# Will this change to a Trainium2 kernel pass its check?

The kernel runs 3 model parts in a row (gemma, jetmoe, whisper) on the 8 cores of one Trainium2 chip. It is written with Tile and Bass and kept as a source tree under src/, which a build step joins into one file. The check builds it, runs it in the instruction-level simulator with the race detector on, and compares the outputs with a reference. The source before the change passes.

## The change

~~~diff
--- a/src/schedule.py
+++ b/src/schedule.py
@@ -18,10 +18,12 @@
 from src.whisper.config import D as D_WHISPER
 from src.whisper.loads import load_first, load_third, second_loads
 from src.whisper.order import (
-    background, before_x, first_norm, first_residual, first_swap, mix, mlp_half as whisper_mlp, queries, scores, second_residual,
+    background, before_x, first_norm, first_residual, mix, mlp_half as whisper_mlp, queries, scores, second_residual,
     self_attention, spread_vectors,
 )
-from src.whisper.plan import open_exchange, place_first, place_late, place_middle, place_small, place_x
+from src.whisper.plan import (
+    open_exchange, open_first_exchange, place_first, place_late, place_middle, place_small, place_x,
+)
 def early_pieces(j, end, after=None):
     first = len(j.ring.slots)
     add_slots(j, end)
@@ -98,6 +100,7 @@
         hand_on(j, i)
     last_products(j, second_loads(w))
     place_small(w)
+    open_first_exchange(w)
     first_norm(w, banks)
     last_rows(j)
     load_third(w)
@@ -106,7 +109,6 @@
     collect_first(j)
     background(w)
 def whisper(j, w):
-    first_swap(w)
     self_attention(w, lambda: last_sums(j))
     end(j)
     place_late(w)
--- a/src/whisper/order.py
+++ b/src/whisper/order.py
@@ -38,13 +38,12 @@
     project_qkv(k, 1)
     out()
     evacuate_qk(k)
+    swap_c(k)
     project_qkv(k, 2)
     evacuate_v(k)
-def first_swap(k):
-    swap_c(k)
-    k.bg.run("T00 T01")
 def self_attention(k, meanwhile):
     run = k.bg.run
+    run("T00 T01")
     self_transposes(k)
     self_scores(k, 0)
     self_scores(k, 1)
@@ -56,29 +55,31 @@
     k.warm(1, 0)
     self_mix_o(k)
     gather_mix_o(k)
+    run("T20")
     self_transposes_c(k)
     self_scores(k, 2)
-    meanwhile()
+    run("T21")
     self_softmax(k, 2)
-    run("k_bias K00 K01 T20")
+    run("T30")
     self_mix_transpose(k, (2,))
     k.warm(1, 4)
     self_mix_c(k)
     gather_mix_c(k)
+    meanwhile()
     row_tables(k)
     clear_middle_head(k)
-    run("K10 K11 T21")
+    run("k_bias K00 K01 K10 K11 T31")
     k.stream.behind(k.middle[0], k.last)
 def first_residual(k):
     run = k.bg.run
     run("M0 own K20")
     k.res1 = residual(k, "residual", k.xb, 4, 0, "res1")
-    o_projection(k, lambda: run("K21 T30"), lambda: run("T31"))
+    o_projection(k, lambda: run("K21"), lambda: run("K30"))
     k.stream.behind(k.middle[1], k.sums_sent)
 def queries(k):
     bg = k.bg
-    bg.run("norms K30")
-    bg.run("T40 K31")
+    bg.run("norms K31")
+    bg.run("T40")
     fold_cq(k)
     bg.loads += k.late
     bg.run("T41 M2")
--- a/src/whisper/plan.py
+++ b/src/whisper/plan.py
@@ -62,6 +62,9 @@
     k.sel = m.tile("small", "sel", [120, 2, P])
     k.tok = m.tile("small", "tok", [120, 2, T])
     k.tokC = m.tile("small", "tokC", [120, TC])
+    k.qkc_in = m.tile("small", "qkc_in", [T, 2, 32])
+def open_first_exchange(k):
+    k.ex_first = k.net.open([k.qkc_in], sends=1, lanes=1)
 def place_late(k):
     m = k.map
     k.PT = m.tile("late1", "PT", [P, 12, 240])
@@ -89,7 +92,6 @@
     k.kcr = m.tile("kv", "kcr", [P, HF])
     k.vr = m.tile("kv", "vr", [P, NF, 192])
     k.vo = m.tile("kv", "vo", [P, NF, P])
-    k.qkc_in = m.tile("land", "qkc_in", [T, 2, 32])
     k.cqc = m.tile("land", "cqc", [T, 64])
     k.MO = m.tile("land", "MO", [P, N_CORES, T])
     k.MC = m.tile("land", "MC", [P, 2, T])
@@ -99,6 +101,6 @@
     k.ST1, k.ST2 = (m.tile("land", n, [T, N_CORES, 2], F32) for n in ("ST1", "ST2"))
     k.Y3 = m.tile("land", "Y3", [P, NK * T])
     k.OUT = m.tile("land", "OUT", [T, N_CORES, CW])
-    k.landing = [k.qkc_in, k.cqc, k.MO, k.MC, k.X1, k.kx, k.kcr, k.vr, k.vo, k.CO, k.CM, k.X2, k.ST1, k.ST2, k.Y3]
-    k.ex = k.net.open([*k.landing, k.OUT], sends=19, lanes=1, ledger=True)
+    k.landing = [k.cqc, k.MO, k.MC, k.X1, k.kx, k.kcr, k.vr, k.vo, k.CO, k.CM, k.X2, k.ST1, k.ST2, k.Y3]
+    k.ex = k.net.open([*k.landing, k.OUT], sends=18, lanes=1, ledger=True)
 
--- a/src/whisper/self_attn.py
+++ b/src/whisper/self_attn.py
@@ -58,5 +58,5 @@
     def moves(par):
         at = (128, 0)[par]
         return [(1, [(k.qkc_in[:, n, :], k.qk[:, n, at : at + 32])]) for n in range(2)]
-    k.ex.swap(moves).wait()
+    k.ex_first.swap(moves).wait()
 
~~~

## Review

The change moves the first exchange of whisper from the start of whisper into first_norm and gives it a tile in the small region. This listing is to show which files src/ holds.

~~~text
$ wc -l src/*
     1 src/NAME
   206 src/build.py
    52 src/common/arena.py
    25 src/common/constants.py
    32 src/common/context.py
   115 src/common/exchange.py
    15 src/common/handover.py
    50 src/common/matmul.py
    59 src/common/norms.py
    48 src/common/order.py
   153 src/common/plan.py
    24 src/common/registers.py
    56 src/common/ring.py
    36 src/common/spread.py
    19 src/common/steps.py
    73 src/common/stream.py
    25 src/common/topology.py
    22 src/common/types.py
    43 src/gemma/attention.py
    29 src/gemma/config.py
    28 src/gemma/down.py
    55 src/gemma/loads.py
    47 src/gemma/mlp.py
    44 src/gemma/oproj.py
   109 src/gemma/order_attention.py
    86 src/gemma/order_mlp.py
    77 src/gemma/plan.py
    74 src/gemma/qkv.py
    71 src/jetmoe/combine.py
    63 src/jetmoe/config.py
    54 src/jetmoe/dispatch.py
   123 src/jetmoe/down.py
    30 src/jetmoe/loads.py
   118 src/jetmoe/order.py
    95 src/jetmoe/overflow.py
    68 src/jetmoe/plan.py
    79 src/jetmoe/route.py
    85 src/jetmoe/routed.py
    61 src/jetmoe/shared.py
    17 src/main.py
   128 src/schedule.py
    59 src/whisper/columns.py
    25 src/whisper/config.py
   111 src/whisper/cross_attn.py
    92 src/whisper/cross_kv.py
    30 src/whisper/layer_norm.py
    38 src/whisper/loads.py
   103 src/whisper/mlp.py
   143 src/whisper/order.py
   103 src/whisper/plan.py
    72 src/whisper/prologue.py
    61 src/whisper/self_attn.py
  3432 total
~~~

The change edits src/whisper/plan.py, where tiles are placed. Which tiles does the small region hold, and how many bytes does each take there?

~~~text
$ cat -n src/whisper/plan.py | sed -n '1,80p'
1	from src.common.arena import Space
2	from src.common.types import F32, N_CORES, P
3	from src.whisper.config import CW, D, HF, NF, NK, NM, T, TC, UP
4	def place_x(k):
5	    k.x_landing = k.map.tile("x", "x", [P, D])
6	    k.x = k.x_landing[0:T, :]
7	def place_first(k):
8	    m: Space = k.map
9	    k.w_qkv = [m.tile("load1", "w_" + n, [P, NK, CW]) for n in "qkv"]
10	    k.w_ck = [m.tile("load1", f"w_ck{n}", [P, 5, 320]) for n in range(2)]
11	    k.b_qkv = m.tile("load1", "b_qkv", [1, 3, CW])
12	    k.b_ck = m.tile("load1", "b_ck", [1, 320])
13	    k.rowsO = m.tile("load1", "rowsO", [3, CW])
14	    k.b_cq = m.tile("load1", "b_cq", [1, CW])
15	    k.mem = [m.tile("load2", f"mem{f}", [P, D]) for f in range(4)]
16	    k.b_cv = m.tile("load2", "b_cv", [1, 320])
17	    k.w_oO = m.tile("load3", "w_oO", [P, N_CORES, CW])
18	    k.w_oC = m.tile("load3", "w_oC", [P, 2, CW])
19	    k.rowsA = m.tile("load3", "rowsA", [2, D])
20	    k.rowsB = m.tile("load3", "rowsB", [4, D])
21	    k.b_qkvb = m.tile("keep", "b_qkvb", [T, 3, CW])
22	    k.lnA = m.tile("keep", "lnA", [P, NK, 2], F32)
23	    k.lnB = m.tile("keep", "lnB", [P, NK, 4])
24	    k.mask = m.tile("keep", "mask", [T, T])
25	    k.second = m.tile("keep", "second", [1, 2])
26	    k.eps = m.tile("keep", "eps", [P, 1], F32)
27	    k.QA, k.QB, k.QC = (m.tile("keep", n, [P, 120]) for n in ("QA", "QB", "QC"))
28	    k.every16 = m.tile("keep", "every16", [P, 16])
29	    k.b_ckf = m.tile("keep", "b_ckf", [P, 3], F32)
30	    k.b_cvb = m.tile("keep", "b_cvb", [P, 320])
31	    k.own = m.tile("keep", "own", [80, 2, 7], F32)
32	    k.xb = m.tile("keep", "xb", [80, 2, T], F32)
33	    k.upGB = m.tile("keep", "upGB", [P, NM, 2], F32)
34	    k.xn = m.tile("temp", "xn", [T, D])
35	    k.qk = m.tile("temp", "qk", [T, 2, CW])
36	    k.v = m.tile("temp", "v", [T, CW])
37	def place_middle(k):
38	    m = k.map
39	    k.mem += [m.tile("w_mid", f"mem{f}", [P, D]) for f in (4, 5)]
40	    k.w_cq = m.tile("w_mid", "w_cq", [P, NK, CW])
41	    k.w_cv = [m.tile("w_mid", f"w_cv{n}", [P, 5, 320]) for n in range(2)]
42	    k.w_coO = m.tile("w_mid", "w_coO", [P, N_CORES, CW])
43	    k.w_up = m.tile("w_up", "w_up", [P, NK, UP])
44	    k.w_coC = m.tile("w_up", "w_coC", [64, 4, CW])
45	    k.b_up = m.tile("w_up", "b_up", [1, UP])
46	    k.w_down = m.tile("w_down", "w_down", [P, NM, D])
47	    k.P = [m.tile(region, f"P{j}", [120, 2 * HF]) for j, region in enumerate(("w_up", "w_down"))]
48	    k.memT = m.tile("memT", "memT", [P, NK, HF])
49	    k.kn = m.tile("kv", "kn", [P, 2 * HF])
50	    k.vn = m.tile("kv", "vn", [P, NF, 320])
51	    k.kco = m.tile("kv", "kco", [P, HF])
52	def place_small(k):
53	    m = k.map
54	    k.hT = m.tile("small", "hT", [P, NK, T])
55	    k.sP = m.tile("small", "sP", [T, 3, T])
56	    k.qkT = m.tile("small", "qkT", [P, 2, T])
57	    k.qkcT = m.tile("small", "qkcT", [64, 2, T])
58	    k.sPT = [m.tile("small", f"sPT{n}", [T, 2 - n, T]) for n in range(2)]
59	    k.mixO = m.tile("small", "mixO", [P, T])
60	    k.mixC = m.tile("small", "mixC", [32, T])
61	    k.s_mx, k.s_nm, k.s_sum, k.s_rl = (m.tile("small", "s_" + n, [T, 3], F32) for n in ("mx", "nm", "sum", "rl"))
62	    k.sel = m.tile("small", "sel", [120, 2, P])
63	    k.tok = m.tile("small", "tok", [120, 2, T])
64	    k.tokC = m.tile("small", "tokC", [120, TC])
65	def place_late(k):
66	    m = k.map
67	    k.PT = m.tile("late1", "PT", [P, 12, 240])
68	    k.cq_rows = m.tile("late1", "cq_rows", [2, 2, CW])
69	    k.row_of = m.tile("late1", "row_of", [2, 2, T])
70	    k.cq_gb = m.tile("late1", "cq_gb", [T, 2, CW], F32)
71	    k.cq = m.tile("late1", "cq", [T, CW])
72	    k.c_mx, k.c_nm, k.c_rl = (m.tile("late1", n, [120, 2], F32) for n in ("c_mx", "c_nm", "c_rl"))
73	    k.c_sum = m.tile("late1", "c_sum", [120, 3], F32)
74	    k.c_R = m.tile("late1", "c_R", [120, 2, T])
75	    k.c_RC = m.tile("late1", "c_RC", [120, TC])
76	    k.norm = m.tile("late1", "norm", [P, T + TC], F32)
77	    k.cmixO = m.tile("late1", "cmixO", [P, T])
78	    k.cmixC = m.tile("late1", "cmixC", [64, TC])
79	    k.res3 = m.tile("late1", "res3", [T, CW], F32)
80	    k.spread3 = m.tile("late2", "spread3", [P, 2, T], F32)
~~~

The change edits src/whisper/order.py. In what order do the transposes, swaps and background pieces run there before the change?

~~~text
$ cat -n src/whisper/order.py | sed -n '1,80p'
1	from src.common.order import Background, look_back
2	from src.common.spread import feature_columns
3	from src.whisper.columns import co_projection, o_projection, residual
4	from src.whisper.config import CW, NK, T
5	from src.whisper.cross_attn import (
6	    cross_mix, cross_norm, cross_out, cross_q, cross_q_tiles, cross_qc_tile, cross_scores, cross_softmax,
7	    cross_spread, cross_transpose, fold_cq, spread_cq, swap_cq,
8	)
9	from src.whisper.cross_kv import kv_units, reads, swap_k, swap_v
10	from src.whisper.layer_norm import ln1_normalize, ln1_transpose
11	from src.whisper.loads import late_loads, middle_loads
12	from src.whisper.mlp import (
13	    down, exchange_partials, final_residual, fold_up, fold_up_columns, gather_output, mlp, reduce_columns, store,
14	)
15	from src.whisper.prologue import clear_middle_head, constants, core_registers, qkv_bias, residual_columns, row_tables
16	from src.whisper.self_attn import (
17	    evacuate_qk, evacuate_v, gather_mix_c, gather_mix_o, project_qkv, self_mix_c, self_mix_o, self_mix_transpose,
18	    self_scores, self_softmax, self_transposes, self_transposes_c, swap_c,
19	)
20	def before_x(k):
21	    k.nc.scalar.preload_act_table_set("natural_log_exp_and_others")
22	    constants(k)
23	    core_registers(k)
24	def spread_vectors(k, banks):
25	    a, b = (bank[:] for bank in banks)
26	    feature_columns(k, k.rowsA, k.lnA, a[:, 0 : 2 * NK].rearrange("p (a n) -> p a n", n=2))()
27	    qkv_bias(k, b[0:T, 0 : 3 * CW].rearrange("t (n c) -> t n c", n=3))
28	def background(k):
29	    k.bg = Background(k, kv_units(k), reads)
30	    k.late = late_loads(k)
31	    k.middle = middle_loads(k)
32	def first_norm(k, banks):
33	    k.warm(6, 0)
34	    ln1_normalize(k)
35	    ln1_transpose(k, banks)
36	    out = residual_columns(k)
37	    project_qkv(k, 0)
38	    project_qkv(k, 1)
39	    out()
40	    evacuate_qk(k)
41	    project_qkv(k, 2)
42	    evacuate_v(k)
43	def first_swap(k):
44	    swap_c(k)
45	    k.bg.run("T00 T01")
46	def self_attention(k, meanwhile):
47	    run = k.bg.run
48	    self_transposes(k)
49	    self_scores(k, 0)
50	    self_scores(k, 1)
51	    run("T10 T11")
52	    k.warm(2, 0)
53	    self_softmax(k, 0)
54	    self_softmax(k, 1)
55	    self_mix_transpose(k, (0, 1))
56	    k.warm(1, 0)
57	    self_mix_o(k)
58	    gather_mix_o(k)
59	    self_transposes_c(k)
60	    self_scores(k, 2)
61	    meanwhile()
62	    self_softmax(k, 2)
63	    run("k_bias K00 K01 T20")
64	    self_mix_transpose(k, (2,))
65	    k.warm(1, 4)
66	    self_mix_c(k)
67	    gather_mix_c(k)
68	    row_tables(k)
69	    clear_middle_head(k)
70	    run("K10 K11 T21")
71	    k.stream.behind(k.middle[0], k.last)
72	def first_residual(k):
73	    run = k.bg.run
74	    run("M0 own K20")
75	    k.res1 = residual(k, "residual", k.xb, 4, 0, "res1")
76	    o_projection(k, lambda: run("K21 T30"), lambda: run("T31"))
77	    k.stream.behind(k.middle[1], k.sums_sent)
78	def queries(k):
79	    bg = k.bg
80	    bg.run("norms K30")
~~~

Before the change the small region holds eleven lines of tiles. The change also edits src/schedule.py in its order of steps. Which steps lie between first_norm and whisper there, and where does open_exchange stand against place_small?

~~~text
$ cat -n src/schedule.py | sed -n '78,128p'
78	    j.map.free("keep", "temp")
79	    place_x(w)
80	    gate_projection(j, w.x_landing)
81	    load_ring(j, RING, None)
82	    up_projection(j)
83	def jetmoe_to_whisper(j, w):
84	    def hand_on(k, i):
85	        cols = batch_columns(i)
86	        n = min(cols.stop, D_WHISPER) - cols.start
87	        if n > 0:
88	            to_everyone(k.ex, w.x_landing, slice(cols.start, cols.start + n), k.near[i][0:OWN:TB, 0, 0:n])
89	    rows(j)
90	    place_first(w)
91	    load_first(w)
92	    w.warm = Warm(w, j.warm.zeros)
93	    before_x(w)
94	    banks = [j.bank[b] for b in j.map.banks("turned")[1]]
95	    spread_vectors(w, banks)
96	    for i in range(LAST):
97	        sum_batch(j, i)
98	        hand_on(j, i)
99	    last_products(j, second_loads(w))
100	    place_small(w)
101	    first_norm(w, banks)
102	    last_rows(j)
103	    load_third(w)
104	    place_middle(w)
105	    open_exchange(w)
106	    collect_first(j)
107	    background(w)
108	def whisper(j, w):
109	    first_swap(w)
110	    self_attention(w, lambda: last_sums(j))
111	    end(j)
112	    place_late(w)
113	    first_residual(w)
114	    store(j, 0)
115	    queries(w)
116	    settle(j)
117	    scores(w)
118	    store(j, 1)
119	    store(j, 2)
120	    mix(w)
121	    second_residual(w)
122	    whisper_mlp(w)
123	def run_program(g, j, w):
124	    gemma(g, j)
125	    gemma_to_jetmoe(g, j)
126	    jetmoe(g, j, w)
127	    jetmoe_to_whisper(j, w)
128	    whisper(j, w)
~~~

The change adds qkc_in to the small region. What places a region, what are the sizes of the regions, and who lies there before?

~~~text
$ cat -n src/common/plan.py | sed -n '1,80p'
1	SBUF_BYTES = 212_832
2	BANK_BYTES = 2048
3	N_BANKS = 8
4	def _stack(base, sizes):
5	    spans = {}
6	    for name, size in sizes.items():
7	        spans[name] = (base, size)
8	        base += size
9	    return spans
10	def _end(spans, name):
11	    return sum(spans[name])
12	_GEMMA = _stack(
13	    0,
14	    {
15	        "hid0": 18432,
16	        "hid1": 18432,
17	        "hid2": 18432,
18	        "hid3": 18432,
19	        "wo": 9216,
20	        "h2": 18432,
21	        "wr": 9216,
22	        "w0": 24576,
23	        "w1": 24576,
24	        "w2": 24576,
25	        "work": 22400,
26	        "keep": 4288,
27	        "gates": 256,
28	    },
29	)
30	_ALL = {"const": (_end(_GEMMA, "gates"), 1568)}
31	_GEMMA["w1_down"] = (_GEMMA["w1"][0], 8064)
32	_GEMMA["rows"] = (_GEMMA["w2"][0], 18432)
33	_GEMMA["mine"] = (_end(_GEMMA, "rows"), 4736)
34	def _slots(*places):
35	    spans = [(_GEMMA[name][0] + offset + 8192 * i, 8192) for name, offset, count in places for i in range(count)]
36	    return {f"slot{i}": span for i, span in enumerate(spans)}
37	_JETMOE = {
38	    **_slots(("w1", 8064, 2), ("wr", 0, 1), ("hid0", 0, 2), ("hid1", 0, 2), ("hid2", 0, 2), ("hid3", 0, 2)),
39	    "shared": (_GEMMA["work"][0], 16896),
40	    "early": (_GEMMA["work"][0] + 16896, 5504),
41	    "gates": _GEMMA["gates"],
42	    "route": (_GEMMA["h2"][0], 4512),
43	    "hidden": (_GEMMA["h2"][0], 3200),
44	    "zeros": (_GEMMA["wr"][0] + 8192, 1024),
45	    "hs_all": (_GEMMA["hid3"][0] + 16384, 11264),
46	    "arrive": (_GEMMA["h2"][0], 8192),
47	    "near": (_GEMMA["h2"][0] + 8192, 10240),
48	    "xT": (_GEMMA["w0"][0], 16384),
49	    "routed": (_GEMMA["w0"][0], 16384),
50	    "rows": (_GEMMA["w0"][0] + 16384, 16256),
51	    "sg": (_GEMMA["rows"][0], 14784),
52	    "temp": (_GEMMA["mine"][0], 3584),
53	    "keep": _GEMMA["keep"],
54	    "send": (_GEMMA["work"][0], 8192),
55	    "dense_a": (_GEMMA["hid3"][0] + 16384, 11264),
56	    "dense_b": (_GEMMA["rows"][0], 11264),
57	    "dense_w": (_GEMMA["h2"][0], 18432),
58	}
59	def _on(name, offset, size):
60	    return (_JETMOE[name][0] + offset, size)
61	_WHISPER = {
62	    "x": (_end(_JETMOE, "temp"), 2560),
63	    "load1": _on("sg", 0, 18432),
64	    "load2": _on("hs_all", 0, 11264),
65	    "load3": _on("shared", 8192, 8704),
66	    "keep": _on("keep", 0, 4288),
67	    "temp": _on("temp", 0, 3584),
68	    "w_mid": _on("slot5", 0, 18432),
69	    "w_up": _on("slot7", 0, 18432),
70	    "w_down": _on("slot3", 0, 18432),
71	    "memT": _on("slot9", 0, 16384),
72	    "kv": _on("routed", 0, 16384),
73	    "land": _on("slot0", 0, 16384),
74	    "small": _on("slot2", 0, 8192),
75	    "residual": _on("early", 0, 5504),
76	    "late1": _on("rows", 0, 12288),
77	    "residual2": _on("rows", 12288, 3968),
78	    "late2": _on("arrive", 0, 8192),
79	}
80	PLAN = {"all": _ALL, "gemma": _GEMMA, "jetmoe": _JETMOE, "whisper": _WHISPER}
~~~

Tiles are placed through Space in src/common/arena.py. How does it compute offsets and wait for the tiles that held the bytes before?

~~~text
$ cat -n src/common/arena.py | sed -n '1,52p'
1	from src.common.plan import BANKS, BANK_BYTES, N_BANKS, PLAN, SBUF_BYTES
2	from src.common.types import BF16, F32, I32
3	_BYTES = {BF16: 2, F32: 4, I32: 4}
4	_ALIGN = 32
5	def bytes_of(shape, dtype):
6	    size = _BYTES[dtype]
7	    for n in shape[1:]:
8	        size *= n
9	    return -(-size // _ALIGN) * _ALIGN
10	class Arena:
11	    def __init__(self, sbuf, psum):
12	        self.sbuf, self.psum = sbuf, psum
13	        self.claims = {}
14	        self.names = set()
15	        self.bank_tiles = 0
16	    def claim(self, layer, region):
17	        key = layer, region
18	        if key not in self.claims:
19	            start, size = PLAN[layer][region]
20	            assert start % _ALIGN == 0 and start + size <= SBUF_BYTES, key
21	            for other, (lo, hi, _) in self.claims.items():
22	                assert start + size <= lo or hi <= start, f"{key} lies on {other}, which is not free"
23	            self.claims[key] = [start, start + size, 0]
24	        return self.claims[key]
25	    def tile(self, layer, region, name, shape, dtype):
26	        claim, size = self.claim(layer, region), bytes_of(shape, dtype)
27	        start, end, used = claim
28	        assert start + used + size <= end, f"{layer} {region}: no room for {name}, {used} + {size} of {end - start}"
29	        assert (layer, name) not in self.names, f"two tiles of {layer} are named {name}"
30	        self.names.add((layer, name))
31	        claim[2] += size
32	        return self.sbuf.tile(list(shape), dtype, name=f"{layer}_{name}", offset=start + used)
33	    def bank(self, layer, bank, shape, dtype, name):
34	        assert 0 <= bank and bank + -(-bytes_of(shape, dtype) // BANK_BYTES) <= N_BANKS
35	        self.bank_tiles += 1
36	        return self.psum.tile(list(shape), dtype, name=f"{layer}_{name}_{self.bank_tiles}", offset=bank * BANK_BYTES)
37	class Space:
38	    def __init__(self, arena, layer):
39	        self.arena, self.layer = arena, layer
40	    def tile(self, region, name, shape, dtype=BF16):
41	        return self.arena.tile(self.layer, region, name, shape, dtype)
42	    def tiles(self, region, specs):
43	        return {name: self.tile(region, name, *spec) for name, *spec in specs}
44	    def free(self, *regions):
45	        for region in regions:
46	            del self.arena.claims[self.layer, region]
47	    def banks(self, what):
48	        return BANKS[self.layer][what]
49	    def bank(self, what, shape, dtype=F32, turn=0):
50	        bank = BANKS[self.layer].get(what, what)
51	        bank = bank[turn % len(bank)] if isinstance(bank, tuple) else bank
52	        return self.arena.bank(self.layer, bank, shape, dtype, what)
~~~

The small region lies on slot2 with 8192 bytes, the land region on slot0 with 16384, and Space never itself waits in the lines read. Not read are the PSUM banks. Which banks does each layer hold?

~~~text
$ cat -n src/common/plan.py | sed -n '80,153p'
80	PLAN = {"all": _ALL, "gemma": _GEMMA, "jetmoe": _JETMOE, "whisper": _WHISPER}
81	BANKS = {
82	    "gemma": {
83	        "xT": (0, 1, 6),
84	        "k": 2,
85	        "v": 3,
86	        "q": (4, 5),
87	        "rot": 7,
88	        "scores": 6,
89	        "pT": 1,
90	        "mix": 7,
91	        "g_a2": 0,
92	        "g_m2": 2,
93	        "y": (2, 3),
94	        "row_y": 1,
95	        "row_x": 7,
96	        "row_z": 0,
97	        "sum_y": 0,
98	        "sum_x": 6,
99	        "sum_z": 0,
100	        "x1T": 0,
101	        "r2": 6,
102	        "w_gate": (4, 2),
103	        "w_up": (5, 3),
104	        "w_gate_section": (0, 2, 4),
105	        "w_up_section": (1, 3, 5),
106	        "y2": (6, 7),
107	    },
108	    "jetmoe": {
109	        "route": 5,
110	        "weigh": 4,
111	        "all": tuple(range(N_BANKS)),
112	        "x_turned": (6, 0),
113	        "shared": (0, 0, 6, 0),
114	        "shared_turned": (6, 7),
115	        "shared_rows": (6, 7),
116	        "gathered": (1, 2, 3, 4, 5, 7),
117	        "dense": (1, 2, 3, 6),
118	        "cut": ({"vector": 0, "scalar": 1}, {"vector": 2, "scalar": 3}, {"vector": 4}, {"scalar": 5}),
119	        "turned": ((6, 7), (6, 7), (6, 7), (6, 7)),
120	        "sums": ({"vector": 0, "scalar": 1}, {"vector": 2, "scalar": 3}, {"vector": 2}, {"scalar": 3}),
121	    },
122	    "whisper": {
123	        "x_own": 1,
124	        "qk": 0,
125	        "v": 1,
126	        "qkT": 5,
127	        "qkcT": 7,
128	        "self_scores": (6, 5, 7),
129	        "self_pT": 6,
130	        "self_mix": 5,
131	        "memT": (0, 1),
132	        "kv": (2, 3, 4),
133	        "kv_last": (6, 7),
134	        "columns": (5, 6),
135	        "gram": 7,
136	        "cq_rows": 0,
137	        "cq_gb": 5,
138	        "cq": 7,
139	        "cqT": 7,
140	        "cqcT": 5,
141	        "cross_scores": (0, 3),
142	        "cross_pT": (0, 1, 3, 4),
143	        "norm": 0,
144	        "cross_mix": (2, 5),
145	        "up_rows": (0, 1),
146	        "upgb": 4,
147	        "x2T": 7,
148	        "up": (0, 1, 2, 3, 4),
149	        "spread3": 6,
150	        "down": (7, 5, 0),
151	        "reduce": 4,
152	    },
153	}
~~~

Steps last_rows, collect_first, last_sums, end and settle of jetmoe now follow the swap, and last_products stands before place_small. Which frees of slots do they carry?

~~~text
$ cat -n src/jetmoe/order.py | sed -n '40,118p'
40	    overflow_counts(k, held)
41	    owned_positions(k)
42	    weigh_rows(k)
43	def fourth_part(k):
44	    overflow_flag(k)
45	    weigh_turn(k)
46	    load_window_starts(k)
47	def begin_start(k):
48	    k.map.free("route")
49	    place_start(k)
50	    k.squares, k.hs = [], []
51	def turn_half(k, b, h, between=lambda: None):
52	    transpose_tile(k, b, h)
53	    between()
54	    evacuate_tile(k, b, h)
55	def gather(k, b):
56	    sum_squares(k, b)
57	    gather_tile(k, b)
58	def shared_tile(k, b, scaled=False):
59	    shared_products(k, b)
60	    if not scaled:
61	        norm_scale(k, b)
62	    k.hs.append(shared_activate(k, b))
63	def last_tiles(k):
64	    last = TB - 1
65	    k.tc.mark_branch_hint_location("dense", "LikelyTaken", engines=FETCHING)
66	    norm_scale(k, last - 1)
67	    gather(k, last)
68	    for h in range(2):
69	        turn_half(k, last, h)
70	    norm_scale(k, last)
71	    slot_scales_prepare(k, 0, last)
72	    slot_scales_prepare(k, last, TB)
73	    shared_tile(k, last - 1, scaled=True)
74	    slot_scales(k)
75	    evacuate_gathered(k, (ND - 1, *range(0, 4)))
76	    shared_products(k, last)
77	    evacuate_gathered(k, range(4, BLOCKS_BEFORE))
78	    for b in range(last):
79	        shared_turn(k, b, k.hs[b])
80	    keep_own_rows(k)
81	def fall_back(k):
82	    with k.tc.If(k.overflows > 0, label="dense"):
83	        dense(k)
84	def gate_projection(k, *hand_over):
85	    place_experts(k)
86	    k.p = Pipeline(k)
87	    open_exchange(k, *hand_over)
88	    gate_section(k, k.p)
89	def up_projection(k):
90	    arrivals = shared_gather(k)
91	    place_routed(k)
92	    up_section(k, k.p)
93	    for arrival in arrivals:
94	        arrival.wait()
95	    place_send(k)
96	def rows(k):
97	    down_section(k, k.p)
98	    k.map.free("sg", "hs_all")
99	    shared_rows_exchange(k)
100	    k.arrivals = [send_rows(k, i) for i in range(LAST)]
101	def last_products(k, beside):
102	    last_products_section(k, k.p, beside)
103	    k.map.free(*(f"slot{i}" for i in range(RING)))
104	def last_rows(k):
105	    last_windows_section(k, k.p)
106	    k.map.free("routed")
107	    k.arrivals.append(send_rows(k, LAST))
108	def collect_first(k):
109	    for i in range(LAST):
110	        collect(k, i)
111	def last_sums(k):
112	    sum_batch(k, LAST)
113	    collect(k, LAST)
114	def end(k):
115	    k.map.free("rows", "early", "arrive")
116	def settle(k):
117	    k.ex.settle()
118	    k.ex.settle_root()
~~~

Not shown is Background, whose run takes the reordered names. How does it run the units, and when is a unit's evacuation traced?

~~~text
$ cat -n src/common/order.py | sed -n '1,48p'
1	from concourse import mybir
2	from src.common.types import P
3	def run(steps, count=None):
4	    while count is None or count > 0:
5	        try:
6	            next(steps)
7	        except StopIteration:
8	            return
9	        if count is not None:
10	            count -= 1
11	def start_after(tc, what, earlier, reason="keep bulk loads out of the exchange's way"):
12	    data = mybir.DependencyInfo(mybir.DependencyClass.Sync, mybir.DependencyReason.DATA)
13	    tc.add_manual_dep(what, earlier.ins.name, data, reason=reason)
14	def ignore(tc, later, earlier, reason):
15	    for one in earlier:
16	        tc.declare_no_dep(later.ins, one.ins, reason=reason)
17	def look_back(nc, tiles):
18	    nc.sync.keepalive_nop([nc.sync.lower_ap(tile[:]) for tile in tiles])
19	WIDTH = 512
20	def make_zeros(k, region):
21	    zeros = k.map.tile(region, "zeros", [P, WIDTH])
22	    k.nc.vector.memset(zeros[:], 0.0)
23	    return zeros
24	class Warm:
25	    def __init__(self, k, zeros, place=None):
26	        self.k, self.zeros = k, zeros
27	        self.place = place or (lambda bank: k.map.bank(bank, [P, WIDTH]))
28	    def __call__(self, count, bank):
29	        out, zeros = self.place(bank), self.zeros
30	        for _ in range(count):
31	            self.k.nc.tensor.matmul(out[:], zeros[:, 0:P], zeros[:], start=True, stop=True)
32	class Background:
33	    def __init__(self, k, units, needs):
34	        self.k, self.units, self.needs = k, units, needs
35	        self.evacuate, self.pending = None, ""
36	        self.loads = []
37	    def run(self, names, load=True):
38	        for name in names.split():
39	            assert not self.pending or not self.needs(name, self.pending), (name, self.pending)
40	            after = self.units.pop(name)()
41	            self.settle()
42	            self.evacuate, self.pending = after, name
43	            if self.loads and load:
44	                self.k.stream.behind([self.loads.pop(0)], self.k.last)
45	    def settle(self):
46	        if self.evacuate:
47	            self.evacuate()
48	        self.evacuate, self.pending = None, ""
~~~

The units T00 to T41 and K00 to K31 come from kv_units in src/whisper/cross_kv.py. Which tiles, banks and engines does each unit read and write, and does any order between T and K break?

~~~text
$ cat -n src/whisper/cross_kv.py | sed -n '1,80p'
1	from itertools import count
2	from src.common.matmul import accumulate, affine, copy, turn
3	from src.common.types import ACT, ALU, BF16, DVE, P, ts
4	from src.whisper.config import HF, NF, NK
5	from src.whisper.prologue import vector_units
6	def transpose(k, f, half):
7	    def unit():
8	        pt = k.map.bank("memT", [P, 5, P], BF16, turn=half)
9	        k.last = turn(k.nc, k.const.ident, [(pt[:, a, :], k.mem[f][:, 5 * half + a :: NK]) for a in range(5)])
10	        dst = k.memT[:, 5 * half : 5 * half + 5, ts(f, P)]
11	        return lambda: copy(k.nc, (DVE, ACT)[half], dst, pt[:])
12	    return unit
13	def k_heads(k, f, n, bank):
14	    cell = {}
15	    dst, bias = k.kn[:, HF * n + 128 * f : HF * n + 128 * f + 128], k.b_ckf[:, n : n + 1]
16	    cols = slice(192 * n, 192 * n + 128)
17	    def multiply(half):
18	        pairs = [(k.w_ck[half][:, a, cols], k.memT[:, 5 * half + a, ts(f, P)]) for a in range(5)]
19	        k.last = accumulate(k.nc, cell["ps"][:], pairs, first=half == 0, last=half == 1)
20	    def first():
21	        cell["ps"] = bank([P, P])
22	        multiply(0)
23	    def second():
24	        multiply(1)
25	        ps = cell["ps"]
26	        if n == 0:
27	            return lambda: k.nc.vector.tensor_scalar(out=dst, in0=ps[:], scalar1=bias, scalar2=None, op0=ALU.add)
28	        return lambda: affine(k.nc, ACT, dst, ps[:], 1.0, bias)
29	    def whole():
30	        first()
31	        return second()
32	    return first, second, whole
33	def k_middle(k, f, bank):
34	    def unit():
35	        ps = bank([P, P])
36	        for a in range(NK):
37	            for b in range(2):
38	                k.nc.tensor.matmul(
39	                    ps[64 * b : 64 * b + 64, :], lhsT=k.w_ck[a // 5][:, a % 5, 128:192],
40	                    rhs=k.memT[:, a, ts(f + b, P)], start=a == 0, stop=a == NK - 1,
41	                )
42	        def out():
43	            for b in range(2):
44	                half = slice(64 * b, 64 * b + 64)
45	                affine(k.nc, ACT, k.kco[0:64, ts(f + b, P)], ps[half, :], 1.0, k.b_ckf[half, 2:3])
46	        return out
47	    return unit
48	def v_frames(k, f, bank):
49	    cell = {}
50	    def pairs(half):
51	        return [(k.memT[:, 5 * half + a, ts(f, P)], k.w_cv[half][:, a, :]) for a in range(5)]
52	    def first():
53	        cell["ps"] = bank([P, 320])
54	        k.last = accumulate(k.nc, cell["ps"][:], pairs(0), last=False)
55	    def second():
56	        ps = cell["ps"]
57	        k.last = accumulate(k.nc, ps[:], pairs(1), first=False)
58	        return lambda: k.nc.vector.tensor_tensor(out=k.vn[:, f, :], in0=ps[:], in1=k.b_cvb[:], op=ALU.add)
59	    return first, second
60	def reads(name, pending):
61	    return pending[0] == "T" and name[0] != "T" and pending[1] == name[1]
62	def kv_units(k):
63	    k.kv_banks, turns = "kv", count()
64	    def bank(shape):
65	        return k.map.bank(k.kv_banks, shape, turn=next(turns))
66	    units = vector_units(k, bank)
67	    for f in range(NF):
68	        v = v_frames(k, f, bank)
69	        for n in range(2):
70	            units[f"T{f}{n}"] = transpose(k, f, n)
71	            for part, unit in zip(("a", "b", ""), k_heads(k, f, n, bank)):
72	                units[f"K{f}{n}{part}"] = unit
73	            units[f"V{f}{n}"] = v[n]
74	        if f % 2 == 0:
75	            units[f"M{f}"] = k_middle(k, f, bank)
76	    return units
77	def swap_k(k, lo, hi):
78	    at = slice(128 * lo, 128 * hi)
79	    def moves(par):
80	        other = (1 - par) * HF
~~~

The room in the small region depends on T, NK, TC and P; src/whisper/config.py likely sets T, NK and TC. What are their values, so that the sum against 8192 can be made?

~~~text
$ cat -n src/whisper/config.py | sed -n '1,25p'
1	from src.common.types import EIGHT, PAIRS
2	T = 96
3	D = 1280
4	NK = 10
5	CW = 160
6	HF = 768
7	NF = 6
8	UP = 640
9	NM = 5
10	EPS = 1e-5
11	SCALE = 0.125
12	MASKED = -(2.0**100)
13	NA, NB, TC = 60, 36, 48
14	def input_shard_spec():
15	    spec = {"mem": ("hbm", None)}
16	    for n in ("w_q", "w_k", "w_v", "w_o", "w_cq", "w_co", "w_up"):
17	        spec[n] = (None, EIGHT)
18	    for n in ("b_q", "b_k", "b_v", "b_o", "b_cq", "b_co", "b_up", "b_down"):
19	        spec[n] = (EIGHT,)
20	    for n in ("w_ck", "w_cv"):
21	        spec[n] = (None, PAIRS)
22	    for n in ("b_ck", "b_cv"):
23	        spec[n] = (PAIRS,)
24	    spec["w_down"] = (EIGHT, None)
25	    return spec
~~~

Background.run leaves a unit's evacuation pending until the next unit, and T40 reads bank 0 by memT (0, 1). With K31 moved ahead, T40 is pending at fold_cq. Does fold_cq take the cq_rows bank, which is also 0, before T40 is evacuated?

~~~text
$ cat -n src/whisper/cross_attn.py | sed -n '1,60p'
1	import concourse.bass as bass
2	from src.common.exchange import slots
3	from src.common.matmul import accumulate, copy, product, scaled_sum, turn
4	from src.common.norms import exponentials, negative_max
5	from src.common.spread import split
6	from src.common.types import ACT, ALU, BF16, DVE, F32, P
7	from src.whisper.config import CW, HF, NA, NB, NK, SCALE, T, TC
8	from src.whisper.layer_norm import token_stats
9	def fold_cq(k):
10	    nc = k.nc
11	    rows = k.map.bank("cq_rows", [2, CW])
12	    pairs = [(k.lnB[:, a, 0:2], k.w_cq[:, a, :]) for a in range(NK)]
13	    k.last = accumulate(nc, rows[:], pairs + [(k.second[:], k.b_cq[:])])
14	    full = k.map.tile("late1", "cq_full", [2, CW], F32)
15	    copy(nc, DVE, full[:], rows[:])
16	    split(nc, k.cq_rows[:, 0, :], k.cq_rows[:, 1, :], full[:])
17	    for n in range(2):
18	        copy(nc, DVE, k.row_of[:, n, :], k.const.ident[0:2, n : n + 1].broadcast_to([2, T]))
19	def spread_cq(k):
20	    ps = k.map.bank("cq_gb", [T, 2, CW])
21	    for n in range(2):
22	        accumulate(k.nc, ps[:, n, :], [(k.row_of[:, n, :], k.cq_rows[:, part, :]) for part in range(2)])
23	    copy(k.nc, ACT, k.cq_gb[:], ps[:])
24	def cross_q(k):
25	    nc = k.nc
26	    ps = k.map.bank("cq", [T, CW])
27	    accumulate(nc, ps[:], [(k.X1[:, a, :], k.w_cq[:, a, :]) for a in range(NK)])
28	    nmean, rstd = token_stats(k, k.ST1, "ln2")
29	    tmp = k.map.tile("late1", "cq_tmp", [T, CW], F32)
30	    scaled_sum(nc, tmp[:], k.cq_gb[:, 0, :], nmean, ps[:])
31	    scaled_sum(nc, k.cq[:], tmp[:], rstd, k.cq_gb[:, 1, :])
32	def cross_q_tiles(k):
33	    pt = k.map.bank("cqT", [P, T], BF16)
34	    turn(k.nc, k.const.ident, [(pt[:], k.cq[:, bass.ds(k.o_at, 128)])])
35	    for tile, n, cols in ((k.QA, NA, slice(0, NA)), (k.QB, NB, slice(NA, T))):
36	        for h in range(2):
37	            p = slice(64 * h, 64 * h + 64)
38	            copy(k.nc, DVE, tile[p, n * h : n * h + n], pt[p, cols])
39	def cross_qc_tile(k):
40	    ptc = k.map.bank("cqcT", [64, TC])
41	    product(k.nc, ptc[:], k.cqc[:], k.const.ident[:T, bass.ds(k.t_at, TC)])
42	    copy(k.nc, DVE, k.QC[0:64, 2 * NB : 120], ptc[:])
43	def cross_scores(k, j):
44	    s = k.map.bank("cross_scores", [120, 3, 512], turn=j)
45	    flat = s[:].rearrange("p b n -> p (b n)")
46	    q = (k.QA, k.QB)[j]
47	    for lo, hi in ((0, 512), (512, 768), (768, 1024), (1024, 1280), (1280, 1536)):
48	        at = lo % HF
49	        if lo < HF:
50	            parts = [(q[:], k.kn[:, bass.ds(k.k_at + at, hi - lo)]), (k.QC[:], k.kco[:, at : at + hi - lo])]
51	        else:
52	            parts = [(q[:], k.kx[:, at : at + hi - lo]), (k.QC[:], k.kcr[:, at : at + hi - lo])]
53	        accumulate(k.nc, flat[:, lo:hi], parts[: 1 + j])
54	    k.scores = flat
55	def cross_softmax(k, j):
56	    jj, w = slice(j, j + 1), 2 * HF // (1 + j)
57	    negative_max(k.nc, k.c_nm[:, jj], k.c_mx[:, jj], k.scores, SCALE)
58	    for n in range(1 + j):
59	        cols = slice(w * n, w * n + w)
60	        exponentials(k.nc, k.P[j][:, cols], k.scores[:, cols], k.c_nm[:, jj], SCALE, k.c_sum[:, j + n : j + n + 1])
~~~

No settle stands between T40 and fold_cq: cq_rows opens bank 0 while T40's copy out of bank 0 is traced inside run("T41 M2"). Does the check stop on this overlap, or does the scheduler order it?

## Verdict

1. The change opens ex_first with qkc_in in small, swaps before last_rows, moves last_sums behind gather_mix_c and shifts the T and K units.
2. Memory: small holds 1920+576+384+384+384+192+192+192+4*32+512+384+96 = 5344 bytes, plus 128 for qkc_in = 5472 of 8192. slot2 is freed in last_products before place_small. Closed for room.
3. K30 now follows T31, whose evacuation is traced when M0 runs. Closed by Background.run.
4. Before, run("T40 K31") traced T40's copy out of bank 0 before fold_cq opened cq_rows on bank 0. Now run("T40") leaves that copy pending, and it is traced only in run("T41 M2"), behind fold_cq's matmuls and DVE copy. T40's copy is also on DVE (half 0).
5. The new tile waits for the old one's last reader, and that reader stands behind fold_cq's copy on DVE, which waits for the new tile. That is a cycle if Tile keeps traced order; its rule was not read, so this stays open and weighs most.

Forecast: deadlock.

## The check

~~~text
tile_stack_gemma_jetmoe_whisper_b.py: 50 modules, 3282 lines
E   concourse.bass_interp.DeadlockException: Deadlock detected!
E   Tile whisper_cq_rows_157_8759 (needed by I-8760, InstMatmult from src/common/matmul.py:4) is waiting for a slot of tag 'offset=0 bytes=2048 bufs=1 align_bytes=32' of pool 'psum' (bufs=1); all of that tag's slots are held by whisper_memT_156_8752.
E   If the tiles on a line above must be live at the same time, raise bufs= for their tag or give some of them another tag.
E   If tiles on the same bytes must be live at the same time, give one of them other bytes, for example with offset= or a larger ring window.
Core 0 deadlocked waiting for tile slot whisper_cq_rows_157_8759 (space=PSUM, bytes=262144, tag=Some("offset=0 bytes=2048 bufs=1 align_bytes=32_psum_98")) in I-8760
(cores stuck: [0]; every core's waits and its program are in check.log)
1 failed
~~~

## Finding the cause

The build stops since cq_rows cannot take bank 0 while memT_156 holds it, which is the pending T40. T30 (bank 0) now also stays pending across row_tables and clear_middle_head. Do these take bank 0?

~~~text
$ cat -n src/whisper/prologue.py | sed -n '1,72p'
1	import concourse.bass as bass
2	from src.common.constants import select
3	from src.common.matmul import copy, product, turn
4	from src.common.registers import by_core
5	from src.common.spread import feature_columns, gather_columns, spread_row
6	from src.common.types import ACT, ALU, AX, BF16, DVE, P, PE
7	from src.whisper.config import CW, EPS, HF, MASKED, NA, NB, NK, T, TC
8	def core_registers(k):
9	    values = dict(
10	        o_at=lambda r: 32 * (r % 2), c_at=lambda r: 128 - 128 * (r % 2), col0=lambda r: CW * r,
11	        k_at=lambda r: HF * (r % 2), t_at=lambda r: TC * (r % 2),
12	    )
13	    for name, value in by_core(k, PE, k.nc.tensor, values).items():
14	        setattr(k, name, value)
15	def constants(k):
16	    nc = k.nc
17	    nc.gpsimd.memset(k.mask[:], 0.0)
18	    select(nc, k.mask[:], ALU.is_ge, MASKED, 0, 1, -1)
19	    nc.vector.memset(k.second[:, 0:1], 0.0)
20	    nc.vector.memset(k.second[:, 1:2], 1.0)
21	    nc.vector.memset(k.eps[:], EPS)
22	    for t in (k.QA, k.QB, k.QC):
23	        nc.vector.memset(t[:], 0.0)
24	    with nc.allow_low_precision("sums of one 1 and zeros"):
25	        by_row = k.const.ident[:].rearrange("p (r s) -> p s r", s=16)
26	        nc.vector.tensor_reduce(out=k.every16[:], in_=by_row, axis=AX, op=ALU.add)
27	def clear_middle_head(k):
28	    for t in (k.kco, k.kcr):
29	        k.nc.gpsimd.memset(t[64:128, :], 0.0)
30	def row_tables(k):
31	    nc = k.nc
32	    nc.gpsimd.memset(k.sel[:], 1.0)
33	    nc.gpsimd.memset(k.tok[:], 0.0)
34	    nc.gpsimd.memset(k.tokC[:], 0.0)
35	    for j, n in enumerate((NA, NB)):
36	        select(nc, k.sel[:, j, 0:64], ALU.is_ge, 0.0, n - 1, -1, 0)
37	        select(nc, k.sel[:, j, 64:128], ALU.is_ge, 0.0, -n, 1, 0)
38	        cols = k.tok[:, j, 0:NA] if j == 0 else k.tok[:, j, NA:T]
39	        select(nc, cols, ALU.not_equal, 1.0, 0, 1, -1)
40	        select(nc, cols, ALU.not_equal, 1.0, -n, 1, -1)
41	    select(nc, k.tokC[:], ALU.not_equal, 1.0, -2 * NB, 1, -1)
42	def qkv_bias(k, ps):
43	    spread_row(k, ps, k.b_qkv[:])
44	    copy(k.nc, ACT, k.b_qkvb[:], ps)
45	def own_columns(k, m):
46	    return bass.ds(k.col0 + m, CW // 2, 2)
47	def residual_columns(k):
48	    pt = k.map.bank("x_own", [80, 2, T], BF16)
49	    turn(k.nc, k.const.ident, [(pt[:, m, :], k.x[:, own_columns(k, m)]) for m in range(2)])
50	    return lambda: copy(k.nc, DVE, k.xb[:], pt[:])
51	def vector_units(k, bank):
52	    nc = k.nc
53	    def k_bias():
54	        ps = bank([P, 3])
55	        for n in range(2):
56	            gather_columns(k, ps[:, n : n + 1], k.b_ck[:, 192 * n : 192 * n + 128])
57	        for lo in (0, 64):
58	            gather_columns(k, ps[lo : lo + 64, 2:3], k.b_ck[:, 128:192])
59	        return lambda: copy(nc, DVE, k.b_ckf[:], ps[:])
60	    def norms():
61	        return feature_columns(k, k.rowsB, k.lnB, bank([P, NK, 4]))
62	    def own():
63	        ps = bank([80, 2, 7])
64	        for m in range(2):
65	            product(nc, ps[:, m, 0:4], k.rowsB[:, own_columns(k, m)], k.const.ident[:4, :4])
66	            gather_columns(k, ps[:, m, 4:7], k.rowsO[:, m::2])
67	        return lambda: copy(nc, DVE, k.own[:], ps[:])
68	    def v_bias():
69	        ps = bank([P, 320])
70	        spread_row(k, ps[:], k.b_cv[:])
71	        return lambda: copy(nc, ACT, k.b_cvb[:], ps[:])
72	    return dict(k_bias=k_bias, norms=norms, own=own, v_bias=v_bias)
~~~

In first_residual, K21 and K30 now run as the two callbacks. Which banks does o_projection take around its callbacks?

~~~text
$ cat -n src/whisper/columns.py | sed -n '1,59p'
1	from src.common.matmul import scaled_sum
2	from src.common.norms import share_sums
3	from src.common.types import ALU, F32, N_CORES
4	from src.whisper.config import D, T
5	def residual(k, region, res, bias, gain, name, more=None):
6	    nc = k.nc
7	    scaled = k.map.tile(region, name + "_g", [80, 2, T], F32)
8	    def each(out, in_, n, op):
9	        for m in range(2):
10	            nc.vector.tensor_scalar(
11	                out=out[:, m, :], in0=in_[:, m, :], scalar1=k.own[:, m, n : n + 1], scalar2=None, op0=op
12	            )
13	    each(res, res, bias, ALU.add)
14	    each(scaled, res, gain, ALU.mult)
15	    final = res
16	    if more is not None:
17	        final = k.map.tile(region, name + "_f", [80, 2, T], F32)
18	        each(final, res, more, ALU.add)
19	    return res, scaled, k.own[:, :, gain], final
20	def project_columns(k, region, tiles, res, name, X, ST, waiting, meanwhile):
21	    nc, split = k.nc, N_CORES
22	    full_res, scaled, gain, final_res = res
23	    half, raw = (k.map.tile(region, name + s, [80, 2, T]) for s in "hr")
24	    yps = [k.map.bank("columns", [80, T], turn=m) for m in range(2)]
25	    order = [(m, n) for m in range(2) for n in range(split)]
26	    order += [(m, n) for m in range(2) for n in range(split, len(tiles))]
27	    for m, n in order:
28	        if (m, n) == (0, split):
29	            waiting()
30	        w, act = tiles[n]
31	        nc.tensor.matmul(yps[m][:], lhsT=w[:, m::2], rhs=act, start=n == 0, stop=n == len(tiles) - 1)
32	    for m in range(2):
33	        scaled_sum(nc, half[:, m, :], yps[m][:], gain[:, m : m + 1], scaled[:, m, :])
34	    gather_x(k, half, X)
35	    for m in range(2):
36	        nc.vector.tensor_tensor(out=raw[:, m, :], in0=yps[m][:], in1=full_res[:, m, :], op=ALU.add)
37	    meanwhile()
38	    scratch = [k.map.tile(region, name + s, shape, F32) for s, shape in (("_st", [T, 2]), ("_junk", [T, T]))]
39	    share_sums(k, k.ex, "gram", raw, D, scratch, ST)
40	    k.sums_sent = k.ex.last_send
41	    full = k.map.tile(region, name + "_full", [80, 2, T], F32)
42	    for m in range(2):
43	        nc.vector.tensor_tensor(out=full[:, m, :], in0=yps[m][:], in1=final_res[:, m, :], op=ALU.add)
44	    return full
45	def gather_x(k, half, dst):
46	    k.ex.everyone(
47	        dst[:].rearrange("p (a m) t -> p a (m t)", m=2), half[:].rearrange("q m t -> q (m t)"),
48	        repeat="R (s a) f -> S (R s) a f", sizes=dict(s=16, a=5),
49	    ).wait()
50	def o_projection(k, waiting, meanwhile):
51	    tiles = [(k.w_oO[:, r, :], k.MO[:, r, :]) for r in range(N_CORES)]
52	    tiles += [(k.w_oC[:, q, :], k.MC[:, q, :]) for q in range(2)]
53	    k.x1f = project_columns(k, "residual", tiles, k.res1, "x1", k.X1, k.ST1, waiting, meanwhile)
54	def co_projection(k, meanwhile):
55	    tiles = [(k.w_coO[:, r, :], k.CO[:, r, :]) for r in range(N_CORES)]
56	    tiles += [
57	        (k.w_coC[:, i, :], k.CM[:, 2 * i : 2 * i + 2, :].rearrange("p r t -> p (r t)")) for i in range(4)
58	    ]
59	    k.x2f = project_columns(k, "residual2", tiles, k.res2, "x2", k.X2, k.ST2, lambda: None, meanwhile)
~~~

Neither row_tables nor clear_middle_head takes a bank in prologue.py, and o_projection takes columns (5, 6) and gram (7) in columns.py, so T30 and T31 meet no new tile there. Does tracing T40's copy ahead of fold_cq remove the tile wait?

The message says whisper_cq_rows_157 waits for the slot at PSUM offset 0, held by whisper_memT_156. That tile is T40's: transpose takes memT bank (0, 1) by half, and Background.run keeps the copy out of it pending until the next unit. In queries the change turned run("norms K30"), run("T40 K31") into run("norms K31"), run("T40"). K31 used to trace T40's copy before fold_cq opened cq_rows on the same bank 0. Now that copy is traced only in run("T41 M2"), after fold_cq's matmuls into cq_rows. The first of these needs the slot, which is not freed before memT's last reader, traced later. With K31 again behind T40, the pending unit at fold_cq is K31, in a kv bank (2, 3, 4).

~~~diff
--- a/src/whisper/order.py
+++ b/src/whisper/order.py
@@ -78,8 +78,8 @@
     k.stream.behind(k.middle[1], k.sums_sent)
 def queries(k):
     bg = k.bg
-    bg.run("norms K31")
-    bg.run("T40")
+    bg.run("norms")
+    bg.run("T40 K31")
     fold_cq(k)
     bg.loads += k.late
     bg.run("T41 M2")
~~~

The build should no longer stop at whisper_cq_rows, since T40's copy is traced before cq_rows opens. The check likely passes with the early swap kept.

~~~text
tile_stack_gemma_jetmoe_whisper_b.py: 50 modules, 3282 lines
E   concourse.bass_interp.WorkerRaceCondition: Worker process crashed during simulation: 2 (exit code 1), 3 (exit code 1), 4 (exit code 1), 5 (exit code 1), 6 (exit code 1), 7 (exit code 1), 8 (exit code 1)
E   Worker 2 raised bass_rust.SemaphoreRace: Pool (I-22701) clears semaphore 137:collective_11_88 from 32 to 0 but is not ordered after these increments of it, which may then land after it:
E     Pool (I-7690) (incremented it to 32)
E   (The other workers' errors are in this exception's `raised`, and on stderr.)
1 failed
~~~

The tile wait is gone; now the clear of collective_11_88 is not ordered after Pool I-7690's increment to 32. Which blocks are settled or released in src/, and is ex_first among them?

~~~text
$ grep -rnE 'settle\(|settle_root|release\(|ex_first|\.unread' src
src/jetmoe/order.py:116:def settle(k):
src/jetmoe/order.py:117:    k.ex.settle()
src/jetmoe/order.py:118:    k.ex.settle_root()
src/whisper/order.py:94:    bg.settle()
src/whisper/order.py:100:    k.bg.settle()
src/whisper/order.py:104:    k.bg.settle()
src/whisper/order.py:138:    k.ex.settle()
src/whisper/plan.py:67:    k.ex_first = k.net.open([k.qkc_in], sends=1, lanes=1)
src/whisper/self_attn.py:61:    k.ex_first.swap(moves).wait()
src/schedule.py:118:    settle(j)
src/gemma/order_mlp.py:35:    k.ex.settle()
src/gemma/order_mlp.py:57:            k.ex_hid.release(k.hid_mine[n % len(k.hid_mine)])
src/gemma/order_mlp.py:76:        k.ex_hid.settle()
src/gemma/order_mlp.py:77:        k.ex.settle()
src/gemma/order_mlp.py:85:    k.ex_out.settle()
src/common/order.py:41:            self.settle()
src/common/order.py:45:    def settle(self):
src/common/exchange.py:42:        self.unread = []
src/common/exchange.py:43:        self.unread_by_root = []
src/common/exchange.py:56:        while any(u[0] is lane for u in self.unread):
src/common/exchange.py:63:            self.unread.append((lane, self.nc.gpsimd.remote_dma_broadcast_local_sem_inc, [src]))
src/common/exchange.py:82:        self.unread.append((lane, EVERY_PAIR, [src for _, src in every]))
src/common/exchange.py:86:        self.unread_by_root += [] if tracked else [(lane, src)]
src/common/exchange.py:97:    def settle_root(self):
src/common/exchange.py:101:                for sent_on, source in self.unread_by_root:
src/common/exchange.py:104:        lane, count, sources = self.unread.pop(0)
src/common/exchange.py:106:    def release(self, tile):
src/common/exchange.py:108:        while any(src.tensor.name == name for u in self.unread for src in u[2]):
src/common/exchange.py:110:    def settle(self):
src/common/exchange.py:112:            total, sources = sum(u[1] for u in self.unread), [src for u in self.unread for src in u[2]]
src/common/exchange.py:113:            self.unread = [(self.lanes[0], total, sources)]
src/common/exchange.py:114:        while self.unread:
~~~

The message gives one increment, I-7690, and one clear, I-22701. What does check.log say of both?

~~~text
$ grep -rnE 'I-7690|I-22701|SemaphoreRace: |collective_1[0-9]_' check.log
29:bass_rust.SemaphoreRace: Pool (I-22701) clears semaphore 137:collective_11_88 from 32 to 0 but is not ordered after these increments of it, which may then land after it:
44:bass_rust.SemaphoreRace: Pool (I-22701) clears semaphore 137:collective_11_88 from 32 to 0 but is not ordered after these increments of it, which may then land after it:
59:bass_rust.SemaphoreRace: Pool (I-22701) clears semaphore 137:collective_11_88 from 32 to 0 but is not ordered after these increments of it, which may then land after it:
74:bass_rust.SemaphoreRace: Pool (I-22701) clears semaphore 137:collective_11_88 from 32 to 0 but is not ordered after these increments of it, which may then land after it:
89:bass_rust.SemaphoreRace: Pool (I-22701) clears semaphore 137:collective_11_88 from 32 to 0 but is not ordered after these increments of it, which may then land after it:
104:bass_rust.SemaphoreRace: Pool (I-22701) clears semaphore 137:collective_11_88 from 32 to 0 but is not ordered after these increments of it, which may then land after it:
119:bass_rust.SemaphoreRace: Pool (I-22701) clears semaphore 137:collective_11_88 from 32 to 0 but is not ordered after these increments of it, which may then land after it:
135:E   Worker 2 raised bass_rust.SemaphoreRace: Pool (I-22701) clears semaphore 137:collective_11_88 from 32 to 0 but is not ordered after these increments of it, which may then land after it:
136:E     Pool (I-7690) (incremented it to 32)
~~~

The list shows settle for the blocks j.ex, ex_hid, ex_out and the two named k.ex, and no settle or release for ex_first. What stands around the settle at src/whisper/order.py line 138?

~~~text
$ cat -n src/whisper/order.py | sed -n '112,143p'
112	    k.nc.scalar.preload_act_table_set("gelu_apprx_tanh_and_others")
113	    value(k, 3)
114	    value(k, 4, load=False)
115	    cross_norm(k, 0)
116	    value(k, 5, load=False)
117	def mix(k):
118	    for j, g in ((0, 0), (1, 0), (0, 1), (1, 1)):
119	        cross_transpose(k, j, g)
120	    k.warm(1, 6)
121	    cross_mix(k, [(g, f) for g in range(2) for f in range(4)] + [(0, 4), (1, 4)], first=True)
122	    cross_norm(k, 1)
123	    cross_spread(k)
124	    k.warm(1, 6)
125	    cross_mix(k, [(0, 5), (1, 5)], last=True)
126	    cross_out(k)
127	def second_residual(k):
128	    fold_up(k)
129	    co_projection(k, lambda: k.warm(2, 3))
130	    fold_up_columns(k)
131	    k.stream.behind(k.bg.loads, k.sums_sent)
132	    final_residual(k)
133	    k.warm(7, 6)
134	def mlp_half(k):
135	    mlp(k)
136	    down(k)
137	    exchange_partials(k)
138	    k.ex.settle()
139	    k.warm(6, 5)
140	    reduce_columns(k)
141	    gather_output(k)
142	    look_back(k.nc, [k.x_landing, *k.w_qkv, *k.w_ck, *k.mem[:4], k.w_oO, k.w_oC, k.rowsB, k.rowsO, k.b_up])
143	    look_back(k.nc, [*k.landing, k.hid, k.y3])
~~~

The log names I-22701 in line 29 and I-7690 in line 136, and the same clear in all seven reports from line 29 to line 119. What do the lines around them say of the source of the increment?

~~~text
$ cat -n check.log | sed -n '14,46p'
14	INFO: coresim phase fork 8 workers: 0.15s wall, 0.13s cpu in this process
15	INFO: coresim phase copy 0.2 GB of inputs into 8 cores (0.3 GB used in place): 0.02s wall, 0.07s cpu in this process
16	Worker 2 failed:
29	bass_rust.SemaphoreRace: Pool (I-22701) clears semaphore 137:collective_11_88 from 32 to 0 but is not ordered after these increments of it, which may then land after it:
31	Worker 6 failed:
44	bass_rust.SemaphoreRace: Pool (I-22701) clears semaphore 137:collective_11_88 from 32 to 0 but is not ordered after these increments of it, which may then land after it:
46	Worker 8 failed:
~~~

Line 138 settles the main block with its ledger alone, and the log gives no source line for I-7690. The lane of ex_first gets increments that no executed wait counts. Does one wait on it clear the race?

The race detector says that Pool clears collective_11_88 from 32 to 0 without being ordered after the increment by a Pool send, I-7690 on worker 2. Block.swap records its lane in that block's own unread list. Before, the swap went through k.ex, whose ledger summed it into the settle at src/whisper/order.py line 138. The change moved it to ex_first, and the grep over src/ shows no settle or release of ex_first. The increments of its lane are thus never waited for on Pool before the clear at the end. That the named semaphore is this lane is likely, since the log gives no source line for it.

~~~diff
--- a/src/whisper/order.py
+++ b/src/whisper/order.py
@@ -135,6 +135,7 @@
     mlp(k)
     down(k)
     exchange_partials(k)
+    k.ex_first.settle()
     k.ex.settle()
     k.warm(6, 5)
     reduce_columns(k)
~~~

Pool waits for the lane of ex_first beside the settle of the main block, so the clear at the end should be ordered after the increment and the race should go away. The check likely passes, as no other lane lost its wait.

~~~text
tile_stack_gemma_jetmoe_whisper_b.py: 50 modules, 3283 lines
Relative error of output 0 in the simulator: 7.878e-03
Relative error of output 1 in the simulator: 8.922e-03
Relative error of output 2 in the simulator: 1.004e-02
1 passed
~~~

The fix was run again with one part left out at a time (lines of the changed kernel):
- src/whisper/order.py:81: needed; without it: E   concourse.bass_interp.DeadlockException: Deadlock detected!
- src/whisper/order.py:138: needed; without it: E   concourse.bass_interp.WorkerRaceCondition: Worker process crashed during simulation: 2 (exit code 1), 3 (exit code 1), 4 (exit code 1), 5 (exit code 1), 6 (exit code 1), 7 (exit code 1), 8 (exit c

## Why

In src/whisper/order.py the change left T40 as the last unit before fold_cq. Background.run keeps a unit's copy pending until the next unit, so T40's copy out of memT, on PSUM bank 0, was traced after fold_cq had opened cq_rows there. The build stopped with cq_rows waiting for memT's slot; with K31 again behind T40 it did not.

That try was expected to pass, but ex_first, which now carried the swap, had no settle, and the run raised a SemaphoreRace on collective_11_88. With k.ex_first.settle() the check passed; leaving out either edit made it fail. That this semaphore is ex_first's lane is likely, not printed.

In the source before and in the version that passed, T40's copy was traced before cq_rows opened and the block that carried the swap was settled.

Read before the verdict: src/whisper/plan.py:1-80, src/whisper/order.py:1-80, src/schedule.py:78-128, src/common/plan.py:1-80, src/common/arena.py:1-52, src/common/plan.py:80-153, src/jetmoe/order.py:40-118, src/common/order.py:1-48, src/whisper/cross_kv.py:1-80, src/whisper/config.py:1-25, src/whisper/cross_attn.py:1-60.
